# Will this change to a Trainium2 kernel pass its check?

The kernel runs 3 model parts in a row (loftr, wavlm, wan) on the 8 cores of one Trainium2 chip. It is written with Tile and Bass and kept as a source tree under src/, which a build step joins into one file. The check builds it, runs it in the instruction-level simulator with the race detector on, and compares the outputs with a reference. The source before the change passes.

## The change

~~~diff
--- a/src/common/attend.py
+++ b/src/common/attend.py
@@ -1,7 +1,7 @@
 from concourse import mybir
 from src.common import softmax
 BF16 = mybir.dt.bfloat16
-def weights(h, k, *, score, banks, p, pT, neg, total, turn_banks):
+def weights(h, k, *, score, banks, p, pT, neg, total, turn_banks, extra=lambda: 0):
     nc, pe, act, dve = h.nc, h.pe, h.act, h.dve
     scored = []
     for b, bank in enumerate(banks):
@@ -24,7 +24,9 @@
     maxima(1)
     ready = [normal(0)]
     maxima(2)
-    ready += [normal(1), normal(2)]
+    ready.append(normal(1))
+    made = extra()
+    ready.append(normal(2))
     for part, bank in enumerate(turn_banks):
         view = bank[:, 0:384].bitcast(BF16)
         for i in range(3):
@@ -37,5 +39,5 @@
         lane, copy = (act, nc.scalar.copy) if part else (dve, nc.vector.tensor_copy)
         lane.wait(pe, turned)
         done[part] = (lane, lane.up(copy(pT[:, part * 6 : part * 6 + 6, :], view.rearrange("p (a t) -> p a t", t=128))))
-    return done
+    return done, made
 
--- a/src/common/stream.py
+++ b/src/common/stream.py
@@ -8,8 +8,8 @@
         self.turn = 0
         self.at = {}
     @contextmanager
-    def block(self, h, name, gate=None, small=None):
-        with h.section(name, [*self.ring, *([small] if small else [])]):
+    def block(self, h, name, gate=None, small=()):
+        with h.section(name, [*self.ring, *small]):
             if gate is not None:
                 sp = self.tc.nc.sync
                 h.sp.up(sp.keepalive_nop([sp.lower_ap(gate[:])]))
--- a/src/schedule.py
+++ b/src/schedule.py
@@ -21,7 +21,7 @@
     arena = Arena(nc)
     h = Hands(tc)
     s = Stream(tc)
-    s.small, s.rows, s.late, s.v = (Lane(tc, None, n) for n in ("small", "rows", "late", "v"))
+    s.small, s.rows, s.late, s.bias = (Lane(tc, None, n) for n in ("small", "rows", "late", "bias"))
     k = arena.plan(consts.ROWS)
     l, w, n = arena.plan(loftr_plan.ROWS), arena.plan(wavlm_plan.ROWS), arena.plan(wan_plan.ROWS)
     ins = {name: v[:] for name, v in ins.items()}
@@ -30,7 +30,7 @@
     y0_all = nc.dram_tensor("y0_all", [8, 80, 768], BF16)
     y1_all = nc.dram_tensor("y1_all", [8, 64, 768], BF16)
     loftr.opening(h, s, k, l, ins)
-    with s.block(h, "stream_loftr", small=s.late):
+    with s.block(h, "stream_loftr", small=[s.late]):
         wan_loads.mem_rows(s, n, ins)
         wan_loads.cross_columns(s, n, ins)
         wan_loads.bias_rows(s.late, nc.sync, n, ins)
@@ -43,13 +43,12 @@
     exchange.scatter(tc, (l["l_pab"][:, :], l["l_pre"][:, :]), pattern=exchange.ROWS)
     loftr.inside(h, k, l)
     wan.mem_columns(h, k, n)
-    with s.block(h, "stream_wavlm", gate=l["l_pab"], small=s.late):
+    with s.block(h, "stream_wavlm", gate=l["l_pab"], small=[s.late, s.bias]):
         loftr_front.later_loads(s, l, ins, ("mdown",))
-        wavlm_loads.bias_loads(s.late, nc.sync, w, ins)
+        wavlm_loads.bias_loads(s.bias, nc.sync, w, ins)
         wavlm_loads.loads(s, w, ins, ("k", "v", "q"))
         wavlm_loads.small_loads(h, s.late, nc.sync, k, w, ins)
         wan_loads.vector_rows(h, s.late, nc.sync, k["rows2"], ins)
-        wan_loads.slot_columns(h, s, n, ins)
     loftr.closing(h, k, l, n)
     with s.block(h, "stream_wavlm_o"):
         wavlm_loads.loads(s, w, ins, ("o",))
@@ -58,15 +57,15 @@
     loftr.rows_out(h, k, l)
     wavlm.vector_table(h, k, w)
     wan.keep_warm(h, k, 10)
-    exchange.quiet_gather(
-        tc, n["n_kv2g"][:, :, :, :, :].rearrange("p t a r c -> p (t a) r c"), flat(n["n_kvs2"], "p t a c -> p (t a) c"),
-        "R p j c -> S p j R c", w["w_vg"][:, :, :])
     wavlm.attention(h, k, w, l["l_y"], l["l_y"][:, :, 0:NA])
-    with s.block(h, "stream_mod", gate=w["w_vg"], small=s.late):
+    with s.block(h, "stream_mod", gate=w["w_vg"], small=[s.late]):
         wavlm_loads.ffn_loads(s, w, ins)
         wan_loads.mod_columns(s, n, ins, 0)
         wan_loads.mod_columns(s, n, ins, 1)
         wan_loads.late_small(h, s.late, nc.sync, n, ins)
+    exchange.quiet_gather(
+        tc, n["n_kv2g"][:, :, :, :, :].rearrange("p t a r c -> p (t a) r c"), flat(n["n_kvs2"], "p t a c -> p (t a) c"),
+        "R p j c -> S p j R c", w["w_vg"][:, :, :])
     exchange.gather(tc, *((flat(w[f"w_xg{c}"]), flat3(w[f"w_nb{c}"])) for c in range(2)))
     wan.cond(h, k, n)
     wan.modulation(h, k, n)
@@ -74,28 +73,29 @@
     exchange.gather(tc, (n["n_modg"][:, :].rearrange("p (r c) -> p r c", r=8), n["n_msend"][:, :]), stream="mod")
     exchange.quiet_gather(tc, y0_all[:, :, :], l["l_ynat"][:, :], "R p f -> S R p f", w["w_xg1"][:, :, :, :])
     with s.block(h, "stream_slots", gate=w["w_xg1"]):
-        wan_loads.square(s, n, ins, "cq", range(0, 3))
+        wan_loads.slot_columns(h, s, n, ins)
+        wan_loads.square(s, n, ins, "cq", range(0, 1))
     wavlm.feed_forward(h, k, w)
     exchange.scatter(tc, *((flat(w[f"w_parts{c}"]), flat(w[f"w_part{c}"])) for c in range(2)))
     wan.spread(h, k, n)
     wan.fold(h, n, range(0, 3))
     wan.keep_warm(h, k, 8)
     with s.block(h, "stream_o", gate=w["w_parts1"]):
-        wan_loads.square(s, n, ins, "cq", range(3, 4))
+        wan_loads.square(s, n, ins, "cq", range(1, 2))
     wavlm.finish(h, k, w)
     wan.input_norm(h, k, n, w)
     exchange.gather(tc, (flat(n["n_ng"]), flat3(n["n_wn"])))
     wan.fold(h, n, range(3, 6))
     wan.keep_warm(h, k, 12)
     with s.block(h, "stream_cq", gate=n["n_ng"]):
-        wan_loads.square(s, n, ins, "o", range(0, 2))
+        wan_loads.square(s, n, ins, "cq", range(2, 4))
     wan.queries_keys(h, k, n)
     exchange.gather(tc, (n["n_sg"][:, :], n["n_srow"][:, :]), pattern="R p f -> S (R p) f")
     wan.values_rope(h, k, n)
     wan.keep_warm(h, k, 6, bank=5)
     with s.block(h, "stream_co", gate=n["n_sg"]):
-        wan_loads.square(s, n, ins, "o", range(2, 4))
-        wan_loads.square(s, n, ins, "co", range(0, 3))
+        wan_loads.square(s, n, ins, "o", range(0, 4))
+        wan_loads.square(s, n, ins, "co", range(0, 1))
     wan.self_attention(h, k, n)
     exchange.scatter(tc, (flat(n["n_recv"]), flat(n["n_send"])))
     wan.normal_keys(h, k, n)
@@ -104,7 +104,7 @@
     wan.zeros(h, n)
     wavlm.rows_out(h, k, w)
     with s.block(h, "stream_last", gate=n["n_recv"]):
-        wan_loads.square(s, n, ins, "co", range(3, 4))
+        wan_loads.square(s, n, ins, "co", range(1, 4))
     wan.token_stages(h, k, n, w)
     with s.block(h, "stream_ffn"):
         wan_loads.feed_forward(s, n, ins)
--- a/src/wan/tokens.py
+++ b/src/wan/tokens.py
@@ -72,7 +72,7 @@
                 start=hh == 0, stop=hh == 1, skip_group_check=True,
             )
         return ins
-    done = attend.weights(
+    done, _ = attend.weights(
         h, k, score=score, banks=h.bank[0:3], p=t["n_p2"], pT=t["n_pT2"], neg=t["n_neg"], total=t["n_tot"], turn_banks=h.bank[3:5]
     )
     for part in range(2):
--- a/src/wavlm/attend.py
+++ b/src/wavlm/attend.py
@@ -5,22 +5,23 @@
 def window_attention(h, k, t):
     nc, pe, act, dve = h.nc, h.pe, h.act, h.dve
     first = (h.me(nc.tensor) // 4) * 4
-    mine = h.me(nc.gpsimd) // 4
+    mine = h.me(nc.vector) // 4
     vg = t["w_vg"][:, :, :].rearrange("p (w a b) f -> p w a b f", w=2, a=2)
-    for b in range(2):
-        ins = nc.gpsimd.tensor_copy(t["w_vn"][b * 64 : b * 64 + 64, :, :], vg[:, mine, :, b, :])
-    values = h.pool.up(ins)
-    h.pool.holds(t["w_vn"], t["w_vg"], at=values)
+    def window_values():
+        for b in range(2):
+            ins = nc.vector.tensor_copy(t["w_vn"][b * 64 : b * 64 + 64, :, :], vg[:, mine, :, b, :])
+        return dve.up(ins)
     def score(pair, out):
         nc.tensor.matmul(out, lhsT=k["flip"][:, :], rhs=t["w_pos"][:, pair, :], start=True, stop=False, skip_group_check=True)
         return nc.tensor.matmul(
             out, lhsT=t["w_qbd"][:, pair, :, :], rhs=t["w_kg"][:, bass.ds(first, 4), pair, :], start=False, stop=True,
             skip_group_check=True,
         )
-    done = attend.weights(
-        h, k, score=score, banks=h.bank[0:3], p=t["w_p"], pT=t["w_pT"], neg=t["w_neg"], total=t["w_sum"], turn_banks=h.bank[3:5],
+    done, values = attend.weights(
+        h, k, extra=window_values, score=score, banks=h.bank[0:3], p=t["w_p"], pT=t["w_pT"], neg=t["w_neg"], total=t["w_sum"], turn_banks=h.bank[3:5],
     )
-    pe.wait(h.pool, values)
+    pe.wait(dve, values)
+    dve.holds(t["w_vg"], at=values)
     for part in range(2):
         bank = h.bank[part]
         pe.wait(*done[part])
~~~

## Review

The change moves the window-value copy from Pool to DVE, adds a bias lane, moves quiet_gather and reshuffles square loads. This read of src/schedule.py is to show the order of sections, gathers and blocks before the change.

~~~text
$ cat -n src/schedule.py | sed -n '1,80p'
1	from src.common import consts, exchange
2	from src.common.arena import Arena, BF16
3	from src.common.lanes import Hands, Lane
4	from src.common.stream import Stream
5	from src.loftr import front as loftr_front
6	from src.loftr import layer as loftr
7	from src.loftr import plan as loftr_plan
8	from src.loftr.config import NA, NB
9	from src.wan import layer as wan
10	from src.wan import loads as wan_loads
11	from src.wan import plan as wan_plan
12	from src.wavlm import layer as wavlm
13	from src.wavlm import plan as wavlm_plan
14	from src.wavlm import qkv as wavlm_loads
15	def flat(t, pattern="p a b c -> p a (b c)"):
16	    return t[:, :, :, :].rearrange(pattern)
17	def flat3(t):
18	    return t[:, :, :].rearrange("p a b -> p (a b)")
19	def run(tc, ins, outs):
20	    nc = tc.nc
21	    arena = Arena(nc)
22	    h = Hands(tc)
23	    s = Stream(tc)
24	    s.small, s.rows, s.late, s.v = (Lane(tc, None, n) for n in ("small", "rows", "late", "v"))
25	    k = arena.plan(consts.ROWS)
26	    l, w, n = arena.plan(loftr_plan.ROWS), arena.plan(wavlm_plan.ROWS), arena.plan(wan_plan.ROWS)
27	    ins = {name: v[:] for name, v in ins.items()}
28	    ins["table"] = nc.inline_tensor(consts.table_data(), name="table_in")[:, :]
29	    ins["percore"] = nc.inline_tensor(consts.per_core_data().reshape(8 * 128, consts.PER_CORE), name="percore_in")[:, :]
30	    y0_all = nc.dram_tensor("y0_all", [8, 80, 768], BF16)
31	    y1_all = nc.dram_tensor("y1_all", [8, 64, 768], BF16)
32	    loftr.opening(h, s, k, l, ins)
33	    with s.block(h, "stream_loftr", small=s.late):
34	        wan_loads.mem_rows(s, n, ins)
35	        wan_loads.cross_columns(s, n, ins)
36	        wan_loads.bias_rows(s.late, nc.sync, n, ins)
37	    wavlm.zeros(h, k, w)
38	    exchange.scatter(tc, (l["l_got"][:, :], l["l_send"][:, :]), pattern=exchange.ROWS)
39	    with s.block(h, "stream_loftr_o", gate=l["l_got"]):
40	        loftr_front.later_loads(s, l, ins, ("o", "mup"))
41	    loftr.queries(h, k, l)
42	    loftr.prefix(h, k, l)
43	    exchange.scatter(tc, (l["l_pab"][:, :], l["l_pre"][:, :]), pattern=exchange.ROWS)
44	    loftr.inside(h, k, l)
45	    wan.mem_columns(h, k, n)
46	    with s.block(h, "stream_wavlm", gate=l["l_pab"], small=s.late):
47	        loftr_front.later_loads(s, l, ins, ("mdown",))
48	        wavlm_loads.bias_loads(s.late, nc.sync, w, ins)
49	        wavlm_loads.loads(s, w, ins, ("k", "v", "q"))
50	        wavlm_loads.small_loads(h, s.late, nc.sync, k, w, ins)
51	        wan_loads.vector_rows(h, s.late, nc.sync, k["rows2"], ins)
52	        wan_loads.slot_columns(h, s, n, ins)
53	    loftr.closing(h, k, l, n)
54	    with s.block(h, "stream_wavlm_o"):
55	        wavlm_loads.loads(s, w, ins, ("o",))
56	    wavlm.project(h, s, k, w, l["l_y"], l["l_y"][:, :, 0:NA])
57	    exchange.gather(tc, (flat(w["w_kg"]), flat3(w["w_ks"])), (w["w_vg"][:, :, :], w["w_vs"][:, :]))
58	    loftr.rows_out(h, k, l)
59	    wavlm.vector_table(h, k, w)
60	    wan.keep_warm(h, k, 10)
61	    exchange.quiet_gather(
62	        tc, n["n_kv2g"][:, :, :, :, :].rearrange("p t a r c -> p (t a) r c"), flat(n["n_kvs2"], "p t a c -> p (t a) c"),
63	        "R p j c -> S p j R c", w["w_vg"][:, :, :])
64	    wavlm.attention(h, k, w, l["l_y"], l["l_y"][:, :, 0:NA])
65	    with s.block(h, "stream_mod", gate=w["w_vg"], small=s.late):
66	        wavlm_loads.ffn_loads(s, w, ins)
67	        wan_loads.mod_columns(s, n, ins, 0)
68	        wan_loads.mod_columns(s, n, ins, 1)
69	        wan_loads.late_small(h, s.late, nc.sync, n, ins)
70	    exchange.gather(tc, *((flat(w[f"w_xg{c}"]), flat3(w[f"w_nb{c}"])) for c in range(2)))
71	    wan.cond(h, k, n)
72	    wan.modulation(h, k, n)
73	    wan.rope_tables(h, k, n)
74	    exchange.gather(tc, (n["n_modg"][:, :].rearrange("p (r c) -> p r c", r=8), n["n_msend"][:, :]), stream="mod")
75	    exchange.quiet_gather(tc, y0_all[:, :, :], l["l_ynat"][:, :], "R p f -> S R p f", w["w_xg1"][:, :, :, :])
76	    with s.block(h, "stream_slots", gate=w["w_xg1"]):
77	        wan_loads.square(s, n, ins, "cq", range(0, 3))
78	    wavlm.feed_forward(h, k, w)
79	    exchange.scatter(tc, *((flat(w[f"w_parts{c}"]), flat(w[f"w_part{c}"])) for c in range(2)))
80	    wan.spread(h, k, n)
~~~

The order is shown to line 80: quiet_gather of n_kv2g stands ahead of wavlm.attention. This read is to show what offsets the wavlm plan gives w_vg and w_vn.

~~~text
$ cat -n src/wavlm/plan.py | sed -n '1,80p'
1	from src.common.arena import BF16, F32
2	ROWS = [
3	    ("w_wk", [128, 6, 768], BF16, "W2", 0),
4	    ("w_wv", [128, 6, 768], BF16, "W2", 9216),
5	    ("w_wq", [128, 6, 768], BF16, "W2", 18432),
6	    ("w_wo", [128, 6, 768], BF16, "W2", 27648),
7	    ("w_wup", [128, 6, 384], BF16, "W2", 36864),
8	    ("w_wdown", [128, 3, 768], BF16, "W2", 41472),
9	    ("w_bias", [6, 5, 128], BF16, "CK", 10336),
10	    ("w_bv", [1, 768], BF16, "CK", 11616),
11	    ("w_mixT", [128, 6, 64], BF16, "CK", 13152),
12	    ("w_vs", [64, 768], BF16, "CK", 13920),
13	    ("w_pos", [128, 6, 256], BF16, "WF", 0),
14	    ("w_qbd", [128, 6, 2, 64], BF16, "WF", 3072),
15	    ("w_vn", [128, 2, 768], BF16, "WF", 4608),
16	    ("w_vg", [64, 8, 768], BF16, "AC", 0),
17	    ("w_kg", [128, 8, 6, 64], BF16, "AC", 12288),
18	    ("w_ks", [128, 6, 64], BF16, "AC", 18432),
19	    ("w_neg", [128, 6], F32, "AC", 19200),
20	    ("w_sum", [128, 6], F32, "AC", 19232),
21	    ("w_x1", [128, 6, 64], F32, "AC", 19456),
22	    ("w_x1b", [128, 6, 64], BF16, "AC", 20992),
23	    ("w_rs", [128, 64], F32, "AC", 21760),
24	    ("w_sq", [128, 6, 64], BF16, "AC", 22016),
25	    ("w_p", [128, 6, 256], BF16, "AC", 25280),
26	    ("w_pT", [128, 12, 128], BF16, "AC", 28352),
27	    ("w_c", [128, 6, 64], F32, "AC", 31424),
28	    ("w_n", [128, 6, 64], F32, "AC", 32960),
29	    *((f"w_nb{c}", [128, 3, 64], BF16, "AC", 34496 + 384 * c) for c in range(2)),
30	    ("w_hid", [128, 3, 512], BF16, "AC", 35264),
31	    *((f"w_xg{c}", [128, 8, 3, 64], BF16, "W2", 3072 * c) for c in range(2)),
32	    *((f"w_part{c}", [128, 8, 3, 64], BF16, "W2", 6144 + 3072 * c) for c in range(2)),
33	    *((f"w_parts{c}", [128, 8, 3, 64], BF16, "W2", 12288 + 3072 * c) for c in range(2)),
34	    ("w_x2", [128, 6, 64], F32, "AC", 25280),
35	    ("w_x2b", [128, 6, 64], BF16, "AC", 26816),
36	    ("w_y", [128, 6, 64], BF16, "AC", 27584),
37	    ("w_ynat", [64, 768], BF16, "AC", 28352),
38	]
~~~

In AC, w_pT spans 28352 to 31424 (12*128*2 = 3072). Where do src lines write or read n_kvs2, n_kv2g, w_pT and w_vg?

~~~text
$ grep -rnE 'n_kvs2|n_kv2g|w_pT\b|w_vg|w_vn|"w_c"|"w_n"|n_junk' src
src/wan/tokens.py:84:                v = t["n_kv2g"][:, rt, 1, :, :].rearrange("p r c -> p (r c)")
src/wan/layer.py:37:        h.pe.holds(t["n_kv2g"], k["ident"], *h.bank[0:3])
src/wan/layer.py:60:        h.act.holds(w["w_c"], w["w_sq"], w["w_rs"], h.bank[7])
src/wan/layer.py:61:        h.dve.holds(w["w_y"], w["w_c"], w["w_rs"], t["n_wn"], *h.bank[6:8])
src/wan/close.py:9:        banks=(h.bank[6], h.bank[7]), c=w["w_c"][:, :, :], sq=w["w_sq"][:, :, :], rs=w["w_rs"][:, :],
src/wan/crosskv.py:36:        lane.holds(t["n_kvs2"], at=lane.up(copy(t["n_kvs2"][:, tt, :, :], bank[:, 0:384].rearrange("p (a c) -> p a c", a=2))))
src/wan/crosskv.py:38:    return t["n_kv2g"][:, tt, 0, :, :].rearrange("p r c -> p (r c)")
src/wan/crosskv.py:44:        act.then(nc.scalar.activation(t["n_junk"][:, :], _rows(t, tt), ACT.Square, accum_out=t["n_r2"][:, tt : tt + 1]))
src/wan/plan.py:17:    ("n_junk", [128, 1536], BF16, "AC", 33472),
src/wan/plan.py:18:    ("n_junk32", [128, 2, 3, 128], F32, "W2", 30720),
src/wan/plan.py:19:    ("n_kvs2", [128, 2, 2, 192], BF16, "AC", 31232),
src/wan/plan.py:20:    ("n_kv2g", [128, 2, 2, 8, 192], BF16, "WM", 0),
src/wan/mod.py:61:            tmp = t["n_junk32"][:, slot, :, :]
src/wavlm/close.py:10:        banks=(h.bank[6], h.bank[7]), c=t["w_c"][:, :, :], sq=t["w_sq"][:, :, :], rs=t["w_rs"][:, :],
src/wavlm/close.py:11:        out=t["w_c"][:, :, :], kt=KT, n=N, eps=EPS, fill=filler(h, k, h.bank[2]),
src/wavlm/close.py:13:    return norms.gain_and_bias(h, x=t["w_c"], out=t[out], gain=k["vecs2"][:, gain : gain + KT], bias=k["vecs2"][:, bias : bias + KT], kt=KT)
src/wavlm/close.py:25:    have = _norm(h, k, t, "w_x1", "w_x1b", x1b, G_A, B_A, "w_n")
src/wavlm/close.py:29:        act.holds(t[f"w_nb{c}"], at=act.up(nc.scalar.copy(t[f"w_nb{c}"][:, :, :], t["w_n"][:, 3 * c : 3 * c + 3, :])))
src/wavlm/close.py:36:        t["w_x2"][:, :, :], bank[:, 0:384].rearrange("p (k n) -> p k n", n=N), t["w_n"][:, :, :], ALU.add))
src/wavlm/plan.py:15:    ("w_vn", [128, 2, 768], BF16, "WF", 4608),
src/wavlm/plan.py:16:    ("w_vg", [64, 8, 768], BF16, "AC", 0),
src/wavlm/plan.py:26:    ("w_pT", [128, 12, 128], BF16, "AC", 28352),
src/wavlm/plan.py:27:    ("w_c", [128, 6, 64], F32, "AC", 31424),
src/wavlm/plan.py:28:    ("w_n", [128, 6, 64], F32, "AC", 32960),
src/wavlm/attend.py:9:    vg = t["w_vg"][:, :, :].rearrange("p (w a b) f -> p w a b f", w=2, a=2)
src/wavlm/attend.py:11:        ins = nc.gpsimd.tensor_copy(t["w_vn"][b * 64 : b * 64 + 64, :, :], vg[:, mine, :, b, :])
src/wavlm/attend.py:13:    h.pool.holds(t["w_vn"], t["w_vg"], at=values)
src/wavlm/attend.py:21:        h, k, score=score, banks=h.bank[0:3], p=t["w_p"], pT=t["w_pT"], neg=t["w_neg"], total=t["w_sum"], turn_banks=h.bank[3:5],
src/wavlm/attend.py:31:                    bank[:, i * 128 : (i + 1) * 128], lhsT=t["w_vn"][:, rt, pair * 128 : (pair + 1) * 128],
src/wavlm/attend.py:32:                    rhs=t["w_pT"][:, pair * 2 + rt, :], start=rt == 0, stop=rt == 1,
src/schedule.py:57:    exchange.gather(tc, (flat(w["w_kg"]), flat3(w["w_ks"])), (w["w_vg"][:, :, :], w["w_vs"][:, :]))
src/schedule.py:62:        tc, n["n_kv2g"][:, :, :, :, :].rearrange("p t a r c -> p (t a) r c"), flat(n["n_kvs2"], "p t a c -> p (t a) c"),
src/schedule.py:63:        "R p j c -> S p j R c", w["w_vg"][:, :, :])
src/schedule.py:65:    with s.block(h, "stream_mod", gate=w["w_vg"], small=s.late):
~~~

In AC, n_kvs2 spans 31232 to 32768 and w_pT spans 28352 to 31424, so they share 192 bytes. The sources show fixed-offset tiles, but not what Tile does with overlaps. Which pages in docs speak of overlapping tensors, keepalive_nop or issue_after?

~~~text
$ grep -rnE 'alloc_sbuf_tensor_at|overlap|tile_critical|keepalive|issue_after|stream=' docs
(library or docs, not printed)
~~~

docs/trainium-docs/programming-models/02-tile.md lines 118 to 177 cover sections, aliases and left-out tensors; the src grep shows n_kvs2 written at crosskv.py line 36. What do these lines say about aliases and left-out tensors?

~~~text
$ cat -n docs/trainium-docs/programming-models/02-tile.md | sed -n '116,180p'
(library or docs, not printed)
~~~

This read is to show how src/wan/crosskv.py writes n_kvs2 and reads n_kv2g.

~~~text
$ cat -n src/wan/crosskv.py | sed -n '1,75p'
1	import math
2	from concourse import mybir
3	from src.common import norms
4	from src.wan.config import D, EPS, G_CK, G_CQ
5	ALU, ACT = mybir.AluOpType, mybir.ActivationFunctionType
6	BF16 = mybir.dt.bfloat16
7	def turn_mem(h, k, t, banks):
8	    nc, pe, act, dve = h.nc, h.pe, h.act, h.dve
9	    for b, bank in enumerate(banks):
10	        view = bank[:, :].bitcast(BF16)
11	        for i in range(4):
12	            for tt in range(2):
13	                at = i * 256 + tt * 128
14	                src = t["n_mem"][:, tt, (b * 4 + i) * 128 : (b * 4 + i) * 128 + 128]
15	                ins = nc.tensor.transpose(view[:, at : at + 128], src, k["ident"][:, :])
16	        turned = pe.up(ins)
17	        lane, copy = (act, nc.scalar.copy) if b % 2 else (dve, nc.vector.tensor_copy)
18	        lane.wait(pe, turned)
19	        have = lane.up(copy(t["n_memT"][:, b * 4 : b * 4 + 4, :], view.rearrange("p (k r) -> p k r", r=256)))
20	        pe.wait(lane, have)
21	def project(h, k, t, banks):
22	    nc, pe = h.nc, h.pe
23	    counts = []
24	    for tt, bank in enumerate(banks):
25	        out = bank[:, 0:384]
26	        nc.tensor.matmul(out, lhsT=k["ones"][0:1, :], rhs=t["n_bckv"][0:1, :], start=True, stop=False)
27	        for kk in range(12):
28	            ins = nc.tensor.matmul(out, lhsT=t["n_memT"][:, kk, tt * 128 : tt * 128 + 128], rhs=t["n_wckv"][:, kk, :], start=False, stop=kk == 11)
29	        counts.append(pe.up(ins))
30	    return counts
31	def store(h, t, banks, counts):
32	    nc, act, dve = h.nc, h.act, h.dve
33	    for tt, bank in enumerate(banks):
34	        lane, copy = (act, nc.scalar.copy) if tt else (dve, nc.vector.tensor_copy)
35	        lane.wait(h.pe, counts[tt])
36	        lane.holds(t["n_kvs2"], at=lane.up(copy(t["n_kvs2"][:, tt, :, :], bank[:, 0:384].rearrange("p (a c) -> p a c", a=2))))
37	def _rows(t, tt):
38	    return t["n_kv2g"][:, tt, 0, :, :].rearrange("p r c -> p (r c)")
39	def normal_keys(h, k, t):
40	    nc, act, dve = h.nc, h.act, h.dve
41	    vecs = k["vecs2"]
42	    nc.vector.tensor_tensor(t["n_gg"][:, :], vecs[:, G_CQ : G_CQ + 12], vecs[:, G_CK : G_CK + 12], ALU.mult)
43	    for tt in range(2):
44	        act.then(nc.scalar.activation(t["n_junk"][:, :], _rows(t, tt), ACT.Square, accum_out=t["n_r2"][:, tt : tt + 1]))
45	    dve.wait(act, norms.rsqrt(h, t["n_r2"][:, :], t["n_r2"][:, :], 1.0 / D, EPS))
46	    for tt in range(2):
47	        ins = nc.vector.tensor_scalar(_rows(t, tt), _rows(t, tt), t["n_r2"][:, tt : tt + 1], None, ALU.mult)
48	    dve.up(ins)
49	def turn_keys(h, k, t, banks):
50	    nc, pe, act, dve = h.nc, h.pe, h.act, h.dve
51	    for b, bank in enumerate(banks):
52	        view = bank[:, :].bitcast(BF16)
53	        for i in range(4):
54	            head = b * 4 + i
55	            for tt in range(2):
56	                src = _rows(t, tt)[:, head * 128 : head * 128 + 128]
57	                ins = nc.tensor.transpose(view[:, i * 256 + tt * 128 : i * 256 + tt * 128 + 128], src, k["ident"][:, :])
58	        turned = pe.up(ins)
59	        lane = act if b % 2 else dve
60	        lane.wait(pe, turned)
61	        for i in range(4):
62	            head = b * 4 + i
63	            out, src, g = t["n_k2T"][:, head, :], view[:, i * 256 : i * 256 + 256], t["n_gg"][:, head : head + 1]
64	            if lane is act:
65	                ins = nc.scalar.activation(out, src, ACT.Copy, scale=g)
66	            else:
67	                ins = nc.vector.tensor_scalar(out, src, g, None, ALU.mult)
68	        lane.up(ins)
~~~

The change drops the hold of w_vn in attend.py (line 13). This read is to show which sections of src/wavlm/layer.py run the attention and which tensors they hold at their end.

~~~text
$ cat -n src/wavlm/layer.py | sed -n '1,75p'
1	from src.common import ffn, vectors
2	from src.common.lanes import GELU, LN_EXP
3	from src.wan.config import ROWS_USED
4	from src.wavlm import attend, close, qkv
5	from src.wavlm.config import B_UP, FF_TILES, KT
6	def _names(t, *names):
7	    return [t["w_" + n] for n in names]
8	def project(h, s, k, t, src, view):
9	    with h.section("wavlm_qkv"):
10	        qkv.project(h, s, k, t, view)
11	        h.pe.holds(src, *_names(t, "wk", "wv", "wq", "bias", "bv"), k["pick64"], k["ones"], *h.bank[2:6])
12	        h.act.holds(t["w_qbd"], *h.bank[2:6])
13	        h.dve.holds(t["w_qbd"], *h.bank[2:6])
14	def vector_table(h, k, t):
15	    with h.section("vectors"):
16	        vectors.turn(h, k["vecs2"], k["rows2"], 0, ROWS_USED, k["ident"], h.bank[7])
17	        h.pe.holds(k["rows2"], k["ident"], h.bank[7])
18	        h.dve.holds(k["vecs2"], h.bank[7])
19	def zeros(h, k, t):
20	    with h.section("wavlm_zeros"):
21	        h.nc.gpsimd.memset(k["rows2"][:, :], 0.0)
22	        h.pool.up(h.nc.gpsimd.memset(t["w_qbd"][:, :, :, :], 0.0))
23	        h.pool.holds(t["w_qbd"], k["rows2"])
24	def attention(h, k, t, src, view):
25	    with h.section("wavlm_attend"):
26	        used = [*h.bank[0:5], *h.bank[6:8]]
27	        attend.window_attention(h, k, t)
28	        close.project(h, k, t, view)
29	        h.table(GELU)
30	        h.pe.holds(*_names(t, "kg", "qbd", "pos", "p", "vn", "pT", "mixT", "wo", "bias", "x1b", "sq"), *used)
31	        h.pe.holds(*(k[n] for n in ("ident", "flip", "pick64", "ones")))
32	        h.act.holds(*_names(t, "p", "pT", "neg", "sum", "mixT", "x1", "x1b", "c", "sq", "rs", "n"), k["vecs2"], *used)
33	        h.dve.holds(*_names(t, "p", "pT", "neg", "sum", "vn", "mixT", "x1", "c", "rs", "n"), src, k["vecs2"], *used)
34	def feed_forward(h, k, t):
35	    with h.section("wavlm_ffn"):
36	        bias = k["vecs2"][:, B_UP : B_UP + FF_TILES]
37	        x = _names(t, "xg0", "xg1")
38	        have = ffn.up(h, x=x, w=t["w_wup"], bias=bias, hid=t["w_hid"], tiles=FF_TILES, rows=128, banks=h.bank)
39	        h.table(LN_EXP)
40	        ffn.down(h, hid=t["w_hid"], w=t["w_wdown"], part=_names(t, "part0", "part1"), tiles=FF_TILES, rows=128, banks=h.bank, have=have, reuse=FF_TILES)
41	        h.pe.holds(*x, *_names(t, "wup", "wdown", "hid"), *h.bank)
42	        h.act.holds(t["w_hid"], k["vecs2"], *h.bank)
43	        h.dve.holds(*h.bank)
44	def finish(h, k, t):
45	    with h.section("wavlm_finish"):
46	        used = [h.bank[2], *h.bank[6:8]]
47	        close.finish(h, k, t)
48	        h.pe.holds(*_names(t, "parts0", "parts1", "bias", "x2b", "sq"), k["pick64"], k["ident"], k["ones"], *used)
49	        h.dve.holds(*_names(t, "x2", "n", "c", "rs", "y"), k["vecs2"], *used)
50	        h.act.holds(*_names(t, "x2", "x2b", "c", "sq", "rs", "y"), k["vecs2"], *used)
51	def rows_out(h, k, t):
52	    with h.section("wavlm_rows"):
53	        close.token_major(h, k, t)
54	        h.pe.holds(t["w_y"], k["ident"], h.bank[3])
55	        h.act.holds(t["w_ynat"], h.bank[3])
~~~

For sections with `done=`, 02-tile.md line 154 counts two tensors as aliases if alloc_sbuf_tensor_at gave them different `name`s and bytes in common (not two placements under one `name`, nor a tensor with a self-built SBTensorHandle); except among the instructions within a body, Tile orders accesses to aliases as if they overlapped in one tensor, even where the bytes differ. layer.py lines 30 and 33 still hold w_vn. common/attend.py line 39 writes w_pT inside the attention, and close.py lines 10 and 11 name w_c as norm scratch. Does close.project, called in the same section, write w_c?

~~~text
$ cat -n src/wavlm/close.py | sed -n '1,40p'
1	from concourse import mybir
2	from src.common import ffn, matmul, norms
3	from src.common.warm import filler
4	from src.wavlm.config import B_A, B_M, EPS, G_A, G_M, KT, N
5	ALU = mybir.AluOpType
6	BF16 = mybir.dt.bfloat16
7	def _norm(h, k, t, x, xb, count, gain, bias, out):
8	    norms.center_and_scale(
9	        h, x=t[x][:, :, :], xb=t[xb], ready=lambda i: i or h.pe.wait(h.act, count), ones=k["ones"][:, :],
10	        banks=(h.bank[6], h.bank[7]), c=t["w_c"][:, :, :], sq=t["w_sq"][:, :, :], rs=t["w_rs"][:, :],
11	        out=t["w_c"][:, :, :], kt=KT, n=N, eps=EPS, fill=filler(h, k, h.bank[2]),
12	    )
13	    return norms.gain_and_bias(h, x=t["w_c"], out=t[out], gain=k["vecs2"][:, gain : gain + KT], bias=k["vecs2"][:, bias : bias + KT], kt=KT)
14	def project(h, k, t, x):
15	    nc, pe, act, dve = h.nc, h.pe, h.act, h.dve
16	    bank = h.bank[2]
17	    matmul.bias_cols(nc, bank[:, 0:384], t["w_bias"][:, 3, :], k["pick64"], 6, N)
18	    pe.wait(act, act.n)
19	    pe.wait(dve, dve.n)
20	    done = pe.up(matmul.weight_cols(nc, bank, t["w_wo"], t["w_mixT"], range(KT), 6, N))
21	    dve.wait(pe, done)
22	    x1 = dve.up(nc.vector.tensor_tensor(t["w_x1"][:, :, :], bank[:, 0:384].rearrange("p (k n) -> p k n", n=N), x, ALU.add))
23	    act.wait(dve, x1)
24	    x1b = act.up(nc.scalar.copy(t["w_x1b"][:, :, :], t["w_x1"][:, :, :]))
25	    have = _norm(h, k, t, "w_x1", "w_x1b", x1b, G_A, B_A, "w_n")
26	    act.wait(*have[0])
27	    act.wait(*have[1])
28	    for c in range(2):
29	        act.holds(t[f"w_nb{c}"], at=act.up(nc.scalar.copy(t[f"w_nb{c}"][:, :, :], t["w_n"][:, 3 * c : 3 * c + 3, :])))
30	def finish(h, k, t):
31	    nc, pe, act, dve = h.nc, h.pe, h.act, h.dve
32	    bank = h.bank[2]
33	    (done,) = ffn.fold(h, k, parts=[t["w_parts0"], t["w_parts1"]], bias=t["w_bias"][:, 4, :], banks=[bank])
34	    dve.wait(pe, done)
35	    x2 = dve.up(nc.vector.tensor_tensor(
36	        t["w_x2"][:, :, :], bank[:, 0:384].rearrange("p (k n) -> p k n", n=N), t["w_n"][:, :, :], ALU.add))
37	    act.wait(dve, x2)
38	    x2b = act.up(nc.scalar.copy(t["w_x2b"][:, :, :], t["w_x2"][:, :, :]))
39	    _norm(h, k, t, "w_x2", "w_x2b", x2b, G_M, B_M, "w_y")
40	def token_major(h, k, t):
~~~

n_kvs2 and w_pT share bytes. Which lines of lib/concourse detect a read of bytes that another tensor has overwritten?

~~~text
$ grep -rnE 'overwritten by|another tensor|stale|uninitiali[sz]ed read|read of unwritten|clobbered by|belongs to|now owned' lib/concourse
(library or docs, not printed)
~~~

close.py lines 10 and 11 show w_c written as norm scratch, and lib/concourse/bass_interp_rust.pyi line 462 speaks of a check on reads; the section that stores n_kvs2 was not shown. Where are store and project of crosskv called?

~~~text
$ grep -rnE 'crosskv|store\(' src/loftr
src/loftr/layer.py:5:from src.wan import crosskv
src/loftr/layer.py:65:        have = close.second_norm(h, k, t, x1b, lambda: counts.extend(crosskv.project(h, k, n, banks)))
src/loftr/layer.py:67:        crosskv.store(h, n, banks, counts)
~~~

bass_interp_rust.pyi line 462 names a default-on check for unwritten bytes or another tensor's bytes. What does that comment say about which reads are checked and how ownership is decided?

~~~text
$ cat -n lib/concourse/bass_interp_rust.pyi | sed -n '440,490p'
(library or docs, not printed)
~~~

bass_interp_rust.pyi lines 461 to 465 say that by default a read of unwritten bytes, or of another tensor's, raises; loftr/layer.py line 67 stores n_kvs2. Which function and section do lines 50 to 75 put that store in?

~~~text
$ cat -n src/loftr/layer.py | sed -n '50,85p'
50	        vectors.turn(h, k["vecs"], t["l_vrows"], 12, 24, k["ident"], h.bank[6])
51	        h.pe.holds(*_names(t, "kT", "qa", "qb", "vrows"), k["ident"], *h.bank[4:7])
52	        h.dve.holds(t["l_sm"], k["causal"], k["vecs"], *h.bank[4:7])
53	def prefix(h, k, t):
54	    with h.section("loftr_prefix"):
55	        attend.before(h, k, t)
56	        h.pe.holds(t["l_got"], k["earlier"], k["every"], *h.bank[0:2])
57	        h.act.holds(t["l_pre"], h.bank[0])
58	        h.dve.holds(t["l_pre"], h.bank[1])
59	def closing(h, k, t, n):
60	    with h.section("loftr_close"):
61	        counts = []
62	        banks = [h.bank[3], h.bank[4]]
63	        mixed = attend.mix(h, k, t)
64	        x1, x1b = close.project(h, k, t, mixed)
65	        have = close.second_norm(h, k, t, x1b, lambda: counts.extend(crosskv.project(h, k, n, banks)))
66	        h.table(GELU)
67	        crosskv.store(h, n, banks, counts)
68	        h.pe.holds(n["n_memT"], n["n_wckv"], n["n_bckv"], at=counts[1])
69	        y = close.feed_forward(h, k, t, have)
70	        h.pe.holds(*_names(t, "sm", "v1", "qa", "qb", "pab", "mix", "mixT", "x1b", "sq", "h", "hid", "wo", "wup", "wdown", "bias"), *h.bank)
71	        h.pe.holds(*(k[n] for n in ("ident", "ones", "pick80")))
72	        h.dve.holds(*_names(t, "rs", "mix", "x1", "xT", "c", "sq", "n", "h", "y"), k["vecs"], *h.bank)
73	        h.act.holds(*_names(t, "mixT", "x1", "x1b", "c", "sq", "hid", "n", "h"), k["vecs"], *h.bank)
74	def rows_out(h, k, t):
75	    with h.section("loftr_rows"):
76	        close.token_major(h, k, t)
77	        h.pe.holds(t["l_y"], k["ident"], h.bank[1])
78	        h.act.holds(t["l_ynat"], h.bank[1])
~~~

The closing code stores n_kvs2 at loftr/layer.py line 67. Does the changed kernel read n_kvs2 after w_pT and w_c overwrote it?

## Verdict

1. The change traces the quiet_gather of n_kvs2 after wavlm.attention and stream_mod; it also moves the w_vn copy from Pool to DVE, adds lane bias and defers slot, cq, o and co loads.
2. n_kvs2 is stored in loftr_close (loftr/layer.py line 67, crosskv.py line 36), before the attention in both versions. It occupies AC 31232 to 32768 (2*2*192*2 = 1536).
3. w_pT occupies AC 28352 to 31424 (12*128*2 = 3072) and w_c 31424 to 32960 (6*64*4 = 1536). Together they cover n_kvs2. The attention writes w_pT (common/attend.py line 39) and w_c (wavlm/close.py lines 10-11).
4. Before, schedule.py lines 61-64 traced the send first, ahead of those writes. Now the send is traced after them, and the rule of 02-tile.md line 154 likely keeps it there.
5. The send then reads bytes last written through w_pT and w_c. The simulator's default check (bass_interp_rust.pyi lines 461-465) raises on that, so this risk likely fires.
6. w_vn and w_vg: pe waits for the DVE count; layer.py lines 30 and 33 hold w_vn. That risk is closed.
7. Deferred loads stay open with low weight. A build refusal or a blocked quiet stream was not excluded either.

Forecast: bad read.

## The check

~~~text
tile_stack_loftr_wavlm_wan.py: 37 modules, 1914 lines
E   concourse.bass_interp.WorkerFailure: Worker process crashed during simulation: 1 (exit code 1), 2 (exit code 1), 3 (exit code 1), 4 (exit code 1), 5 (exit code 1), 6 (exit code 1), 7 (exit code 1), 8 (exit code 1)
E   Worker 1 raised RuntimeError: Attempt to read data for sbuf tensor timed_kernel/n_kvs2_218 (id: 131) accessed memory that's potentially conflicting with
E     - timed_kernel/w_pT_168 (debug: Some(OpDebugInfo(OpDebugInfoData { op_name: None, tensorizer_id: None, filename: Some("tile_stack_loftr_wavlm_wan.py"), lineno: Some(25), bass_funcname: Some("common_arena__Arena.place"), kernel_name: Some("test_tile_stack_loftr_wavlm_wan:timed_kernel"), 
E     - timed_kernel/w_c_169 (debug: Some(OpDebugInfo(OpDebugInfoData { op_name: None, tensorizer_id: None, filename: Some("tile_stack_loftr_wavlm_wan.py"), lineno: Some(25), bass_funcname: Some("common_arena__Arena.place"), kernel_name: Some("test_tile_stack_loftr_wavlm_wan:timed_kernel"), 
E    [len(self.mem_ids) = 186]
E   caused by RuntimeError: in instruction I-1397: OpDebugInfo(OpDebugInfoData { op_name: None, tensorizer_id: None, filename: Some("tile_stack_loftr_wavlm_wan.py"), lineno: Some(196), bass_funcname: Some("common_exchange___sends"), kernel_name: Some("test_tile_stack_loftr_wavlm_wan:timed_kernel"), 
E   (The other workers' errors are in this exception's `raised`, and on stderr.)
1 failed
~~~

## Finding the cause

The run raised a read of n_kvs2 conflicting with w_pT and w_c, sent from exchange._sends. One way to keep the later send is another place for n_kvs2, such as AC from 35264, where w_hid lies too. Which loftr tiles lie in AC and the other regions?

~~~text
$ cat -n src/loftr/plan.py | sed -n '1,70p'
1	from src.common.arena import BF16, F32
2	ROWS = [
3	    ("l_wk", [128, 6, 768], BF16, "W1", 0),
4	    ("l_wv", [128, 6, 768], BF16, "W1", 9216),
5	    ("l_wq", [128, 6, 768], BF16, "W1", 18432),
6	    ("l_wo", [128, 6, 768], BF16, "W1", 27648),
7	    ("l_wup", [128, 6, 1536], BF16, "W1", 36864),
8	    ("l_wdown", [128, 12, 768], BF16, "W1", 55296),
9	    ("l_bias", [12, 5, 128], BF16, "CK", 7264),
10	    ("l_bv", [1, 768], BF16, "CK", 8544),
11	    ("l_vrows", [128, 128], BF16, "CK", 10080),
12	    ("l_xrow", [80, 768], BF16, "AC", 1856),
13	    ("l_xT", [128, 6, 80], BF16, "AC", 3392),
14	    ("l_c", [128, 6, 80], F32, "AC", 4352),
15	    ("l_sq", [128, 6, 80], BF16, "AC", 6272),
16	    ("l_rs", [128, 80], F32, "AC", 7232),
17	    ("l_n", [128, 6, 80], BF16, "AC", 7552),
18	    ("l_h", [128, 6, 80], BF16, "AC", 8512),
19	    ("l_kT", [128, 6, 80], BF16, "AC", 9472),
20	    ("l_e1", [128, 480], F32, "AC", 10432),
21	    ("l_e2", [128, 480], F32, "AC", 12352),
22	    ("l_qa", [128, 12, 128], BF16, "WM", 0),
23	    ("l_qb", [128, 12, 128], BF16, "WM", 3072),
24	    ("l_v1", [80, 12, 65], BF16, "AC", 16192),
25	    ("l_knat", [80, 768], BF16, "AC", 17760),
26	    ("l_send", [128, 780], BF16, "AC", 19296),
27	    ("l_got", [128, 780], BF16, "AC", 26496),
28	    ("l_pre", [128, 780], BF16, "AC", 28064),
29	    ("l_pab", [128, 780], BF16, "AC", 29632),
30	    ("l_sm", [80, 12, 128], BF16, "WM", 6144),
31	    ("l_x1", [128, 6, 80], F32, "AC", 36864),
32	    ("l_mix", [80, 768], BF16, "AC", 10432),
33	    ("l_mixT", [128, 6, 80], BF16, "AC", 12352),
34	    ("l_x1b", [128, 6, 80], BF16, "AC", 17760),
35	    ("l_hid", [128, 12, 80], BF16, "AC", 20864),
36	    ("l_y", [128, 6, 80], BF16, "AC", 22784),
37	    ("l_ynat", [80, 768], BF16, "AC", 23744),
38	]
~~~

The loftr plan gives the places of the loftr tiles in AC. Which of them do the steps around the store, second_norm and feed_forward in src/loftr/close.py, read and write?

~~~text
$ cat -n src/loftr/close.py | sed -n '1,60p'
1	from concourse import mybir
2	from src.common import matmul, norms
3	from src.common.warm import filler
4	from src.loftr.config import B_M, EPS, G_M, KT, N
5	ALU, ACT = mybir.AluOpType, mybir.ActivationFunctionType
6	BF16 = mybir.dt.bfloat16
7	def project(h, k, t, mixed):
8	    nc, pe, act, dve = h.nc, h.pe, h.act, h.dve
9	    matmul.bias_cols(nc, h.bank[5][:, 0:480], t["l_bias"][0:6, 2, :], k["pick80"], 6, N)
10	    pe.wait(act, mixed)
11	    done = pe.up(matmul.weight_cols(nc, h.bank[5], t["l_wo"], t["l_mixT"], range(KT), 6, N))
12	    dve.wait(pe, done)
13	    x1 = dve.up(nc.vector.tensor_tensor(t["l_x1"][:, :, :], h.bank[5][:, 0:480].rearrange("p (k n) -> p k n", n=N), t["l_xT"][:, :, :], ALU.add))
14	    act.wait(dve, x1)
15	    return x1, act.up(nc.scalar.copy(t["l_x1b"][:, :, :], t["l_x1"][:, :, :]))
16	def second_norm(h, k, t, x1b, between):
17	    norms.center_and_scale(
18	        h, x=t["l_x1"][:, :, :], xb=t["l_x1b"], ready=lambda i: i or h.pe.wait(h.act, x1b), ones=k["ones"][:, :],
19	        banks=(h.bank[1], h.bank[2]), c=t["l_c"][:, :, :], sq=t["l_sq"][:, :, :], rs=t["l_rs"][:, :],
20	        out=t["l_n"][:, :, :], kt=KT, n=N, eps=EPS, fill=filler(h, k, h.bank[3]), gaps=(3, 0),
21	    )
22	    between()
23	    return norms.gain_and_bias(h, x=t["l_n"], out=t["l_h"], gain=k["vecs"][:, G_M : G_M + KT], bias=k["vecs"][:, B_M : B_M + KT], kt=KT)
24	def feed_forward(h, k, t, have):
25	    nc, pe, act, dve = h.nc, h.pe, h.act, h.dve
26	    for lane, count in have:
27	        pe.wait(lane, count)
28	    hid = []
29	    for part in range(2):
30	        bank = h.bank[6 + part]
31	        matmul.bias_cols(nc, bank[:, 0:480], t["l_bias"][0:12, 4, :], k["pick80"], 6, N, first=part * 6)
32	        done = pe.up(matmul.weight_cols(nc, bank, t["l_wup"], t["l_h"], range(KT), 6, N, first=part * 6))
33	        act.wait(pe, done)
34	        hid.append(act.up(nc.scalar.activation(
35	            t["l_hid"][:, part * 6 : part * 6 + 6, :], bank[:, 0:480].rearrange("p (k n) -> p k n", n=N), ACT.Gelu_apprx_tanh)))
36	    matmul.bias_cols(nc, h.bank[0][:, 0:480], t["l_bias"][0:6, 3, :], k["pick80"], 6, N)
37	    for part in range(2):
38	        pe.wait(act, hid[part])
39	        ins = matmul.weight_cols(nc, h.bank[0], t["l_wdown"], t["l_hid"], range(6 * part, 6 * part + 6), 6, N, last=part == 1)
40	    done = pe.up(ins)
41	    dve.wait(pe, done)
42	    return dve.up(nc.vector.tensor_tensor(
43	        t["l_y"][:, :, :], h.bank[0][:, 0:480].rearrange("p (k n) -> p k n", n=N), t["l_x1"][:, :, :], ALU.add))
44	def token_major(h, k, t):
45	    nc, pe, act = h.nc, h.pe, h.act
46	    view = h.bank[1][0:N, 0:384].bitcast(BF16)
47	    for i in range(KT):
48	        ins = nc.tensor.transpose(view[:, i * 128 : (i + 1) * 128], t["l_y"][:, i, :], k["ident"][:, :])
49	    act.wait(pe, pe.up(ins))
50	    return act.up(nc.scalar.copy(t["l_ynat"][:, :], view))
~~~

The places of the constants are not shown yet. Which rows of src/common/consts.py place tiles, and in which regions?

~~~text
$ grep -rnE '"(W1|W2|WM|WF|CK|AC)"' src/common
src/common/consts.py:9:    ("ident", [128, 128], BF16, "CK", 0),
src/common/consts.py:10:    ("flip", [128, 128], BF16, "CK", 256),
src/common/consts.py:11:    ("swap", [128, 128], BF16, "CK", 512),
src/common/consts.py:12:    ("ones", [128, 128], BF16, "CK", 768),
src/common/consts.py:13:    ("causal", [80, 80], BF16, "CK", 1024),
src/common/consts.py:14:    ("pick80", [12, 12, 80], BF16, "CK", 1184),
src/common/consts.py:15:    ("pick64", [12, 12, 64], BF16, "CK", 3104),
src/common/consts.py:16:    ("earlier", [128, 128], BF16, "CK", 4640),
src/common/consts.py:17:    ("every", [128, 128], BF16, "CK", 4896),
src/common/consts.py:18:    ("percore", [128, PER_CORE], F32, "CK", 6688),
src/common/consts.py:19:    ("cols", [128, 4], BF16, "CK", 16128),
src/common/consts.py:20:    ("vecs", [128, 24], F32, "CK", 6752),
src/common/consts.py:21:    ("vecs2", [128, 104], F32, "CK", 6848),
src/common/consts.py:22:    ("rows2", [128, 128], BF16, "WF", 7680),
src/common/consts.py:23:    ("eye", [128, 128], F32, "AC", 0),
src/common/consts.py:24:    ("table", [128, TABLE - 128], F32, "AC", 20864),
~~~

The consts grep shows no tile in WM there, and loftr's WM tiles end at 9216. In WM, n_kv2g ends at 12288, n_wckv starts at 18432, and n_k2T holds the bytes between, written in turn_keys after the send. Does n_kvs2 at WM 12288 pass the check with the later send kept?

The message names a read of n_kvs2 from exchange._sends that meets bytes of w_pT and w_c. In src/wan/plan.py line 19, n_kvs2 lies at AC 31232 to 32768 (2*2*192*2 = 1536). w_pT covers AC 28352 to 31424 (12*128*2) and w_c 31424 to 32960 (6*64*4). crosskv.store fills n_kvs2 in loftr_close. The attention then writes w_pT (common/attend.py) and w_c (wavlm/close.py, _norm). The change moved the quiet_gather of n_kvs2 in src/schedule.py from before wavlm.attention to after stream_mod, so its traced order is store, overwrite, send. In the failing run the send thus met the attention's bytes. The placement suited the earlier send, not the later one.

~~~diff
--- a/src/wan/plan.py
+++ b/src/wan/plan.py
@@ -16,7 +16,7 @@
     ("n_memT", [128, 12, 256], BF16, "W2", 27648),
     ("n_junk", [128, 1536], BF16, "AC", 33472),
     ("n_junk32", [128, 2, 3, 128], F32, "W2", 30720),
-    ("n_kvs2", [128, 2, 2, 192], BF16, "AC", 31232),
+    ("n_kvs2", [128, 2, 2, 192], BF16, "WM", 12288),
     ("n_kv2g", [128, 2, 2, 8, 192], BF16, "WM", 0),
     ("n_k2T", [128, 12, 256], BF16, "WM", 12288),
     ("n_modg", [128, 72], F32, "CK", 15456),
~~~

The kernel likely passes. n_kvs2 at WM 12288 to 13824 shares bytes with n_k2T (12288 to 18432), which turn_keys writes after the send. The bytes of n_kvs2 thus likely stay intact from loftr_close to the moved quiet_gather, and its read meets its own last writes.

~~~text
tile_stack_loftr_wavlm_wan.py: 37 modules, 1914 lines
Relative error of output 0 in the simulator: 3.018e-03
Relative error of output 1 in the simulator: 8.436e-03
Relative error of output 2 in the simulator: 8.074e-03
1 passed
~~~

## Why

In src/schedule.py the change traces the quiet_gather of n_kvs2 after wavlm.attention instead of before it. src/wan/plan.py placed n_kvs2 at AC 31232 to 32768, on bytes shared with w_pT (28352 to 31424) and w_c (31424 to 32960). crosskv.store fills n_kvs2 in loftr_close, the attention then writes w_pT and w_c, and the send afterwards reads n_kvs2. The failing run names that read, from exchange._sends, in conflict with w_pT and w_c. Moving n_kvs2 alone to WM 12288, with the later send kept, made the check pass.

Here the send of n_kvs2 held when traced before the attention's writes to the shared bytes, or when n_kvs2 shared no bytes with w_pT and w_c, and failed when traced after those writes on shared bytes.

Read before the verdict: src/schedule.py:1-80, src/wavlm/plan.py:1-80, docs/trainium-docs/programming-models/02-tile.md:116-180, src/wan/crosskv.py:1-75, src/wavlm/layer.py:1-75, src/wavlm/close.py:1-40, lib/concourse/bass_interp_rust.pyi:440-490, src/loftr/layer.py:50-85.
